# Will this change to a Trainium2 kernel pass its check?

The kernel runs 3 model parts in a row (tinystar, lstm, stablelm) on the 8 cores of one Trainium2 chip. It is written with Tile and Bass and kept as a source tree under src/, which a build step joins into one file. The check builds it, runs it in the instruction-level simulator with the race detector on, and compares the outputs with a reference. The source before the change passes.

## The change

~~~diff
--- a/src/common/arena.py
+++ b/src/common/arena.py
@@ -1,7 +1,7 @@
 import random
 import concourse.bass as bass
 from concourse import mybir
-SBUF_LIMIT = 190 * 1024
+SBUF_LIMIT = 192 * 1024
 BANK_BYTES = 2048
 ALIGN = 64
 WIDTH = {mybir.dt.float32: 4, mybir.dt.int32: 4, mybir.dt.uint32: 4, mybir.dt.bfloat16: 2}
--- a/src/common/exchange.py
+++ b/src/common/exchange.py
@@ -33,9 +33,10 @@
                 self.cc.wait_inc(sem, arrived, acquire=[out])
         return out
     def on_first(self, store):
-        for arm in self.k.tc.SwitchCoreId([ENGINES["SP"]], n=ARMS):
-            if arm.logical % CORES == 0:
-                store()
+        with self.k.tc.issue_after(self.k.stream.last.ins):
+            for arm in self.k.tc.SwitchCoreId([ENGINES["SP"]], n=ARMS):
+                if arm.logical % CORES == 0:
+                    store()
 def slot(buffer, rank):
     return buffer[:, rank] if buffer.space == MemoryType.SB else buffer[rank]
 def route(logical, rank):
--- a/src/common/norm.py
+++ b/src/common/norm.py
@@ -1,4 +1,4 @@
-from src.common.kit import ALU, BF16, F32
+from src.common.kit import ACT, ALU, BF16, F32
 from src.common.arena import Span
 P, STATS, AGGR = 128, 6, 2
 def spans(prefix, width, first, last):
@@ -22,5 +22,8 @@
     nc = k.nc
     for i in range(n):
         s = source(i)
+        if i % 3 == 2:
+            nc.scalar.activation(out=out[:, i, :], in_=ps[:, s * P : (s + 1) * P], func=ACT.Identity, scale=gain[:, i : i + 1], bias=bias[:, i : i + 1])
+            continue
         nc.vector.tensor_scalar(out=out[:, i, :], in0=ps[:, s * P : (s + 1) * P], scalar1=gain[:, i : i + 1], scalar2=bias[:, i : i + 1], op0=ALU.mult, op1=ALU.add)
 
--- a/src/common/stream.py
+++ b/src/common/stream.py
@@ -11,19 +11,21 @@
         self.k, self.next, self.live, self.gate, self.last = k, 0, {}, None, None
     def hold(self, arrived):
         self.gate = arrived
-    def load(self, out, src):
+    def load(self, out, src, queue=None):
         if self.gate is not None:
             self.k.nc.gpsimd.tensor_copy(out=corner(out), in_=corner(self.gate))
             self.gate = None
-        load = self.k.nc.sync.dma_start(out=out, in_=src)
+        load = (queue or self.k.nc.sync).dma_start(out=out, in_=src)
+        if queue is not None:
+            return
         if self.last is not None:
             behind(self.k, load, self.last, "stream order")
         self.last = load
-    def ring(self, name, shape, src):
+    def ring(self, name, shape, src, queue=None):
         tile = self.k.arena.fresh(f"ring{self.next % SLOTS}", shape, BF16)
         self.next += 1
-        for cols, part in src if isinstance(src, list) else [(None, src)]:
-            self.load(tile[:] if cols is None else tile[:, :, cols], part)
+        for cut, part in src if isinstance(src, list) else [(None, src)]:
+            self.load(tile[:] if cut is None else tile[:, cut], part, queue)
         self.live[name] = tile
     def take(self, name):
         return self.live.pop(name)
--- a/src/common/transpose.py
+++ b/src/common/transpose.py
@@ -2,4 +2,7 @@
 def blocks(k, out, src, n):
     for i in range(n):
         k.nc.tensor.transpose(out[:, i * P : (i + 1) * P], src[:, i * P : (i + 1) * P], k.consts.ident[:])
+def spread_blocks(k, out, src, n):
+    for i in range(n):
+        k.nc.tensor.transpose(out[:, i * P : (i + 1) * P], src[:].rearrange("p (f n) -> p n f", n=n)[:, i, :], k.consts.ident[:])
 
--- a/src/lstm/start.py
+++ b/src/lstm/start.py
@@ -15,11 +15,11 @@
         first, count = first + n, count - n
     return out
 def own_block(k):
-    a, mine = k.arena, bass.ds(k.pid % SOURCE_K, 1)
+    a, mine = k.arena, bass.ds(k.nc.gpsimd.partition_id() % SOURCE_K, 1)
     own = a.tile("l_x_own")[:].rearrange("p (i c j) -> p i c j", c=CORES, j=RUN)
-    k.nc.sync.dma_start(out=own[:, 0], in_=a.tile("l_xT1")[:, :, mine, :].rearrange("p c k j -> p c (k j)"))
+    k.nc.gpsimd.dma_start(out=own[:, 0], in_=a.tile("l_xT1")[:, :, mine, :].rearrange("p c k j -> p c (k j)"))
     for i in range(2):
-        k.nc.sync.dma_start(out=own[:, 1 + i], in_=a.tile("l_xT2")[:, :, i, mine, :].rearrange("p c k j -> p c (k j)"))
+        k.nc.gpsimd.dma_start(out=own[:, 1 + i], in_=a.tile("l_xT2")[:, :, i, mine, :].rearrange("p c k j -> p c (k j)"))
 def state(k):
     a, nc = k.arena, k.nc
     ps = a.bank(7, [P, K + 2, SEQS], BF16)
--- a/src/schedule.py
+++ b/src/schedule.py
@@ -8,7 +8,7 @@
 from src.stablelm import inputs as s_inputs, load as s_load, plan as s_plan, project as s_project, qkv as s_qkv, rope, score, soft, value
 from src.stablelm.config import CHUNKS, EARLY
 from src.tinystar import attend, ffn, finish, load as t_load, plan as t_plan, project as t_project, qkv as t_qkv
-from src.tinystar.config import LAYERS
+from src.tinystar.config import LAYERS, P, RUN
 STAGES = ["setup"] + [f"t{i}.{s}" for i in range(LAYERS) for s in ("norm", "qkv", "attend", "proj", "ffn")]
 STAGES += ["hand"] + [f"l{s}" for s in range(STEPS)] + ["sscore", "ssoft", "svalue", "sproj", "end"]
 def all_spans():
@@ -17,15 +17,16 @@
     names = " ".join("abc"[: len(tile.shape) - lead])
     return tile[:].rearrange(f"p r {names} -> p r ({names})") if len(tile.shape) > 3 else tile[:]
 def tinystar(k, ahead):
-    t_load.weights(k, 0, "kv")
-    t_load.tokens(k)
+    x_in = t_load.tokens(k)
+    t_load.weights(k, 0, "kv", k.nc.scalar)
+    k.stream.hold(x_in[P - RUN :])
     t_load.weights(k, 0, "q")
     t_load.vectors(k)
     t_load.mask(k)
     t_load.blanks(k)
     with k.exchange.session({f"kv{i}": k.arena.tile(f"t_kv_all{i}")[:] for i in range(LAYERS)}):
         for layer in range(LAYERS):
-            hT = t_qkv.normed(k, layer, "g_a", "b_a", 7)
+            hT = t_qkv.normed(k, layer, 0, 7, x_in if layer == 0 else None)
             every = t_qkv.keys_values(k, layer, hT)
             k.stream.hold(every)
             for part in ("o", "up"):
@@ -44,7 +45,7 @@
                     t_load.weights(k, 1, part)
                 s_load.weights(k)
             t_project.attention_out(k, layer, mixT)
-            hT = t_qkv.normed(k, layer, "g_m", "b_m", 5)
+            hT = t_qkv.normed(k, layer, 1, 5)
             ffn.ffn(k, layer, hT)
             if layer == 0:
                 ahead.turn(0)
@@ -72,10 +73,10 @@
                 l_project.step_rows(k, s - 1, states[s])
             between.step(s, states)
             if s == 0:
-                y0_all = k.exchange.to_first("y0", y0[:])
-            if s == 4:
-                finish.store(k, y0_all)
+                between.y0 = k.exchange.to_first("y0", y0[:])
         l_project.step_rows(k, STEPS - 1, states[STEPS])
+QKV_BLOCKS = {3: (0, 2), 4: (2, 8), 5: (8, 12), 6: (12, 16)}
+SCORED_EARLY = 3
 class Between:
     def __init__(self, k):
         self.k, self.raw = k, {}
@@ -96,28 +97,24 @@
             s_inputs.gather(k)
         if s == 3:
             self.hT = s_qkv.normed(k)
-        if s == 4:
             self.ps = s_qkv.start(k)
-        if 4 <= s < 6:
-            s_qkv.products(k, self.ps, self.hT, range(8 * (s - 4), 8 * (s - 3)))
-        if s == 5:
+        if s in QKV_BLOCKS:
+            s_qkv.products(k, self.ps, self.hT, range(*QKV_BLOCKS[s]))
+        if s == 6:
             self.qkv = s_qkv.rows(k, self.ps)
             rope.turn(k, self.qkv)
             score.new_key(k, self.qkv)
-        if s == 6:
             self.qd, self.ps = score.columns(k, self.qkv), score.start(k)
-        if s >= 6:
-            for c in range(2 * (s - 6), 2 * (s - 5)):
+        if s == 7:
+            for c in range(SCORED_EARLY):
                 score.past(k, self.ps, self.qd, c)
-        self.turn(EARLY + s - 1)
+        if s >= 1:
+            self.turn(EARLY + s - 2)
 def stablelm(k, begun):
-    for c in range(4, CHUNKS):
+    for c in range(SCORED_EARLY, CHUNKS):
         score.past(k, begun.ps, begun.qd, c)
     sT = score.stored(k, begun.ps)
-    for c in range(EARLY + STEPS, 2 * CHUNKS):
-        begun.load(c)
     p = soft.softmax(k, sT)
-    s_load.out_weight(k)
     new_ps = value.new_part(k, begun.qkv)
     pd, ps = value.columns(k, p), value.start(k)
     for c in range(CHUNKS):
@@ -138,7 +135,11 @@
     last |= {"y2": k.arena.tile("s_y2_all")[:], "mixT": flat(k.arena.tile("s_mixT_all"), 2)}
     with k.exchange.session(last):
         parts = [l_project.send(k, n) for n in range(len(PARTS))]
-        stablelm(k, begun)
+        for c in range(EARLY + STEPS, 2 * CHUNKS):
+            begun.load(c)
+        s_load.out_weight(k)
+        finish.store(k, begun.y0)
         for n, every in enumerate(parts):
             l_project.store(k, n, every)
+        stablelm(k, begun)
 
--- a/src/stablelm/config.py
+++ b/src/stablelm/config.py
@@ -11,6 +11,7 @@
 SCALE, EPS = 0.125, 1e-6
 CHUNK = 16
 CHUNKS = SEQS // CHUNK
+RAWS = 3
 TURN = 4
 EARLY = 3
 
--- a/src/stablelm/load.py
+++ b/src/stablelm/load.py
@@ -1,6 +1,6 @@
 from src.common.kit import U32
 from src.common.params import Params
-from src.stablelm.config import CHUNK, K, LO, OWN_WIDTH, P, ROT, TURN
+from src.stablelm.config import CHUNK, K, LO, OWN_WIDTH, P, RAWS, ROT, TURN
 def vectors(k):
     rows = lambda name: k.ins[f"stablelm_{name}"].rearrange("(n p) -> n p", p=P)
     k.params["s"] = Params(k, "s", [(n, K, [(rows(n), 0, 0)]) for n in ("g_a", "b_a")], bank=6)
@@ -19,7 +19,7 @@
     view = k.ins[f"stablelm_{name}_past"].rearrange("b h (s l) e -> (h s) b (l e)", l=LO)
     return view[:, chunk * CHUNK : (chunk + 1) * CHUNK, :]
 def keys(k, chunk):
-    raw = k.arena.fresh(f"s_raw{chunk % 2}")
+    raw = k.arena.fresh(f"s_raw{chunk % RAWS}")
     k.stream.load(raw[:], cache(k, "k", chunk))
     return raw
 def turn(k, chunk, raw):
--- a/src/stablelm/plan.py
+++ b/src/stablelm/plan.py
@@ -1,7 +1,7 @@
 from src.common import norm, params
 from src.common.arena import Span
 from src.common.kit import BF16, CORES, F32
-from src.stablelm.config import CHUNK, CHUNKS, EARLY, HALF, HEAD, HI, K, LO, OWN, OWN_WIDTH, P, PAST, ROT, SEQS, WIDTH
+from src.stablelm.config import CHUNK, CHUNKS, EARLY, HALF, HEAD, HI, K, LO, OWN, OWN_WIDTH, P, PAST, RAWS, ROT, SEQS, WIDTH
 PARAM_ROWS = 2 * K
 def spans():
     z = "end"
@@ -34,7 +34,7 @@
     ]
     come = ["t0.ffn", "t0.ffn", "t1.ffn"] + [f"l{s}" for s in range(8)] + ["sscore"] * (2 * CHUNKS - EARLY - 8)
     out += [Span(f"s_k{i}", [P, CHUNK, LO * HEAD], BF16, come[i], "sscore") for i in range(CHUNKS)]
-    out += [Span(f"s_raw{i}", [P, CHUNK, LO * HEAD], BF16, "t0.attend", "l5") for i in range(2)]
+    out += [Span(f"s_raw{i}", [P, CHUNK, LO * HEAD], BF16, "t0.attend" if i < 2 else "t1.ffn", "l6") for i in range(RAWS)]
     out += [Span(f"s_v{i}", [P, CHUNK, LO * HEAD], BF16, come[CHUNKS + i], "svalue") for i in range(CHUNKS)]
     return out
 
--- a/src/tinystar/load.py
+++ b/src/tinystar/load.py
@@ -4,19 +4,24 @@
 from src.common.params import Params
 from src.tinystar import peak
 from src.tinystar.config import BLOCKS, CHUNKS, DOWN_ROWS, HEAD, HIDDEN, KH, KW, LAYERS, MASKED, P, RUN, UP_COLS, WIDTH
+NORMS = ("g_a", "b_a", "g_m", "b_m")
 def tokens(k):
     a, nc = k.arena, k.nc
     x_in = a.tile("t_x_in")
     view = k.ins["tinystar_x"].rearrange("(i c j) d -> i c j d", i=BLOCKS, c=CORES)
     for i in range(BLOCKS):
         nc.scalar.dma_start(out=x_in[RUN * i : RUN * (i + 1), :], in_=view[i, bass.ds(k.pid_act, 1), :, :].rearrange("c j d -> (c j) d"))
-    nc.vector.tensor_copy(a.tile("t_x")[:], x_in[:])
+    nc.gpsimd.tensor_copy(a.tile("t_x")[:], x_in[:])
+    return x_in
 def vectors(k):
     rows = lambda name: k.ins[f"tinystar_{name}"].rearrange("l (n p) -> (l n) p", p=P)
-    entries = [(n, LAYERS * KW, [(rows(n), 0, 0)]) for n in ("g_a", "b_a", "b_q", "g_m", "b_m")]
-    entries += [("b_up", LAYERS * KH, [(rows("b_up"), 0, 0)])]
+    entries = [("b_q", LAYERS * KW, [(rows("b_q"), 0, 0)]), ("b_up", LAYERS * KH, [(rows("b_up"), 0, 0)])]
     entries += [("b_kv", LAYERS, [(k.ins["tinystar_b_k"], 0, 0), (k.ins["tinystar_b_v"], 0, HEAD)])]
     k.params["t"] = Params(k, "t", entries, bank=7)
+    raw, cols = k.arena.tile("t_norms_in"), k.arena.tile("t_norms")
+    for i, name in enumerate(NORMS):
+        k.nc.scalar.dma_start(out=raw[:, i], in_=k.ins[f"tinystar_{name}"].rearrange("l (p k) -> p l k", p=P))
+    k.nc.gpsimd.tensor_copy(cols[:], raw[:])
     bias = k.arena.tile("t_bias")
     for i, name in enumerate(("b_o", "b_down")):
         src = k.ins[f"tinystar_{name}"].rearrange("l d -> (l d)").unsqueeze(0)
@@ -32,18 +37,20 @@
     k.nc.gpsimd.memset(k.arena.tile("t_qz")[:], 0.0)
     k.nc.gpsimd.memset(k.arena.tile("t_values")[:], 1.0)
     peak.constants(k)
-def weights(k, layer, part):
+def weights(k, layer, part, queue=None):
     w = lambda name: k.ins[f"tinystar_w_{name}"][layer]
     by_k = lambda ap: ap.rearrange("(k p) n -> p k n", p=P)
+    by_p = lambda ap: ap.rearrange("(p k) n -> p k n", p=P)
     s = k.stream
     if part == "kv":
-        s.ring(f"kv{layer}", [P, KW, P], [(slice(0, HEAD), by_k(w("k"))), (slice(HEAD, P), by_k(w("v")))])
+        s.ring(f"kv{layer}", [P, 2, KW, HEAD], [(0, by_p(w("k"))), (1, by_p(w("v")))], queue)
     if part in ("q", "o"):
+        view = (by_p if part == "q" else by_k)(w(part))
         for half in range(2):
-            s.ring(f"{part}{layer}{half}", [P, KW // 2, WIDTH], by_k(w(part))[:, half * KW // 2 : (half + 1) * KW // 2, :])
+            s.ring(f"{part}{layer}{half}", [P, KW // 2, WIDTH], view[:, half * KW // 2 : (half + 1) * KW // 2, :])
     if part == "up":
         for i in range(HIDDEN // UP_COLS):
-            s.ring(f"up{layer}{i}", [P, KW, UP_COLS], by_k(w("up"))[:, :, i * UP_COLS : (i + 1) * UP_COLS])
+            s.ring(f"up{layer}{i}", [P, KW, UP_COLS], by_p(w("up"))[:, :, i * UP_COLS : (i + 1) * UP_COLS])
     if part == "down":
         for i in range(KH // DOWN_ROWS):
             s.ring(f"down{layer}{i}", [P, DOWN_ROWS, WIDTH], by_k(w("down"))[:, i * DOWN_ROWS : (i + 1) * DOWN_ROWS, :])
--- a/src/tinystar/plan.py
+++ b/src/tinystar/plan.py
@@ -5,7 +5,7 @@
 from src.tinystar.config import BLOCKS, CHUNKS, KH, KW, LAYERS, P, RUN, WIDTH
 from src.tinystar.mix import SUMMED
 FIRST, LAST, END = "t0.norm", "t1.ffn", "hand"
-PARAM_ROWS = 5 * LAYERS * KW + LAYERS * KH + LAYERS
+PARAM_ROWS = LAYERS * KW + LAYERS * KH + LAYERS
 def spans():
     a, z = "setup", LAST
     out = norm.spans("t", WIDTH, FIRST, z) + params.spans("t", PARAM_ROWS, a, "t0.norm", z)
@@ -15,6 +15,8 @@
         Span("t_core", [P, 1], F32, a, a),
         Span("t_order", [P, CHUNKS, RUN], F32, a, a),
         Span("t_mask", [P, CHUNKS, RUN], BF16, a, z),
+        Span("t_norms_in", [P, 4, LAYERS, KW], BF16, a, "t0.norm"),
+        Span("t_norms", [P, 4, LAYERS, KW], F32, a, z),
         Span("t_bias", [1, 2 * LAYERS * WIDTH], BF16, a, z),
         Span("t_hT", [P, KW, P], BF16, FIRST, z),
         Span("t_qz", [P, KW, 2, P], BF16, a, z),
--- a/src/tinystar/qkv.py
+++ b/src/tinystar/qkv.py
@@ -1,21 +1,21 @@
 from src.common import norm, transpose
 from src.common.kit import ALU, BF16, F32
 from src.tinystar.config import BLOCKS, CHUNKS, EPS, HEAD, KW, NORM_CHUNK, P, RUN, WIDTH
-def normed(k, layer, gain, bias, bank):
+def normed(k, layer, which, bank, x=None):
     a = k.arena
-    unit = norm.centre(k, "t", a.tile("t_x")[:], WIDTH, EPS, NORM_CHUNK)
+    unit = norm.centre(k, "t", (x or a.tile("t_x"))[:], WIDTH, EPS, NORM_CHUNK)
     ps = a.bank(bank, [P, WIDTH], BF16)
-    transpose.blocks(k, ps, unit, KW)
-    hT = a.fresh("t_hT")
-    p = k.params["t"]
-    norm.gain_bias(k, hT, ps, p.col(gain, layer * KW, KW), p.col(bias, layer * KW, KW), KW)
+    transpose.spread_blocks(k, ps, unit, KW)
+    hT, cols = a.fresh("t_hT"), a.tile("t_norms")
+    norm.gain_bias(k, hT, ps, cols[:, 2 * which, layer], cols[:, 2 * which + 1, layer], KW)
     return hT
 def keys_values(k, layer, hT):
     nc, a = k.nc, k.arena
     w = k.stream.take(f"kv{layer}")
     ps = a.bank(2, [P, P])
     for i in range(KW):
-        nc.tensor.matmul(ps[:], lhsT=w[:, i, :], rhs=hT[:, i, :], start=i == 0, stop=i == KW - 1)
+        for n in range(2):
+            nc.tensor.matmul(ps[n * HEAD : (n + 1) * HEAD, :], lhsT=w[:, n, i, :], rhs=hT[:, i, :], start=i == 0, stop=i == KW - 1)
     mine = a.fresh("t_kv")
     nc.vector.tensor_scalar(out=mine[:], in0=ps[:], scalar1=k.params["t"].col("b_kv", layer, 1), scalar2=None, op0=ALU.add)
     return k.exchange.gather(f"kv{layer}", mine[:])
~~~

## Review

The diff moves loads, stores and turns in src/schedule.py, including finish.store, begun.load and the stablelm call. What order of loads, turns, holds and exchanges did the source have before the change, from tinystar down to the end of the file?

~~~text
$ cat -n src/schedule.py | sed -n '12,91p'
12	STAGES = ["setup"] + [f"t{i}.{s}" for i in range(LAYERS) for s in ("norm", "qkv", "attend", "proj", "ffn")]
13	STAGES += ["hand"] + [f"l{s}" for s in range(STEPS)] + ["sscore", "ssoft", "svalue", "sproj", "end"]
14	def all_spans():
15	    return consts.spans("setup", "end") + stream.spans("setup", "t1.ffn") + t_plan.spans() + l_plan.spans() + s_plan.spans()
16	def flat(tile, lead):
17	    names = " ".join("abc"[: len(tile.shape) - lead])
18	    return tile[:].rearrange(f"p r {names} -> p r ({names})") if len(tile.shape) > 3 else tile[:]
19	def tinystar(k, ahead):
20	    t_load.weights(k, 0, "kv")
21	    t_load.tokens(k)
22	    t_load.weights(k, 0, "q")
23	    t_load.vectors(k)
24	    t_load.mask(k)
25	    t_load.blanks(k)
26	    with k.exchange.session({f"kv{i}": k.arena.tile(f"t_kv_all{i}")[:] for i in range(LAYERS)}):
27	        for layer in range(LAYERS):
28	            hT = t_qkv.normed(k, layer, "g_a", "b_a", 7)
29	            every = t_qkv.keys_values(k, layer, hT)
30	            k.stream.hold(every)
31	            for part in ("o", "up"):
32	                t_load.weights(k, layer, part)
33	            qz = t_qkv.queries(k, layer, hT)
34	            keys, values = t_qkv.spread(k, every)
35	            if layer == 0:
36	                ahead.load(0)
37	                ahead.load(1)
38	            else:
39	                l_load.weights(k)
40	            mixT = attend.attend(k, qz, keys, values)
41	            t_load.weights(k, layer, "down")
42	            if layer == 0:
43	                for part in ("kv", "q"):
44	                    t_load.weights(k, 1, part)
45	                s_load.weights(k)
46	            t_project.attention_out(k, layer, mixT)
47	            hT = t_qkv.normed(k, layer, "g_m", "b_m", 5)
48	            ffn.ffn(k, layer, hT)
49	            if layer == 0:
50	                ahead.turn(0)
51	                ahead.turn(1)
52	            else:
53	                ahead.load(2)
54	    return finish.rounded(k)
55	def lstm(k, y0, y0T, between):
56	    slots = {n: flat(k.arena.tile(f"l_xT{n[1]}"), 2) for n in ("x1", "x2")}
57	    slots |= {f"state{s}": k.arena.tile(f"l_state{s}")[:] for s in range(1, STEPS + 1)}
58	    slots |= {"x3": k.arena.tile("s_x")[:], "y0": finish.buffer(k)}
59	    with k.exchange.session(slots), by_hand(k, "PE", "DVE", "ACT", "POOL"):
60	        l_start.inputs(k, y0T)
61	        twice = l_start.state(k)
62	        l_start.own_block(k)
63	        k.stream.hold(slots["x2"])
64	        states = [k.arena.tile("l_state0")[:]]
65	        for s in range(STEPS):
66	            if s % PAIR == 0:
67	                banks = l_step.input_parts(k, s)
68	            l_step.state_part(k, s, banks, states[s])
69	            mine, twice = l_step.cell(k, s, banks, twice)
70	            states.append(l_step.spread(k, s, mine))
71	            if s > 0:
72	                l_project.step_rows(k, s - 1, states[s])
73	            between.step(s, states)
74	            if s == 0:
75	                y0_all = k.exchange.to_first("y0", y0[:])
76	            if s == 4:
77	                finish.store(k, y0_all)
78	        l_project.step_rows(k, STEPS - 1, states[STEPS])
79	class Between:
80	    def __init__(self, k):
81	        self.k, self.raw = k, {}
82	    def load(self, chunk):
83	        if chunk < CHUNKS:
84	            self.raw[chunk] = s_load.keys(self.k, chunk)
85	        elif chunk < 2 * CHUNKS:
86	            s_load.values(self.k, chunk - CHUNKS)
87	    def turn(self, chunk):
88	        if chunk < CHUNKS:
89	            s_load.turn(self.k, chunk, self.raw.pop(chunk))
90	    def step(self, s, states):
91	        k = self.k
~~~

The lines showed the old order: chunks 0 and 1 turned after layer 0's ffn, chunk 2 loaded in layer 1, finish.store at step 4 inside the lstm session. What do Between.step and stablelm do per step, and in which session does the end of the file run?

~~~text
$ cat -n src/schedule.py | sed -n '87,146p'
87	    def turn(self, chunk):
88	        if chunk < CHUNKS:
89	            s_load.turn(self.k, chunk, self.raw.pop(chunk))
90	    def step(self, s, states):
91	        k = self.k
92	        if s > 0:
93	            k.stream.hold(states[s])
94	        self.load(EARLY + s)
95	        if s == 2:
96	            s_inputs.gather(k)
97	        if s == 3:
98	            self.hT = s_qkv.normed(k)
99	        if s == 4:
100	            self.ps = s_qkv.start(k)
101	        if 4 <= s < 6:
102	            s_qkv.products(k, self.ps, self.hT, range(8 * (s - 4), 8 * (s - 3)))
103	        if s == 5:
104	            self.qkv = s_qkv.rows(k, self.ps)
105	            rope.turn(k, self.qkv)
106	            score.new_key(k, self.qkv)
107	        if s == 6:
108	            self.qd, self.ps = score.columns(k, self.qkv), score.start(k)
109	        if s >= 6:
110	            for c in range(2 * (s - 6), 2 * (s - 5)):
111	                score.past(k, self.ps, self.qd, c)
112	        self.turn(EARLY + s - 1)
113	def stablelm(k, begun):
114	    for c in range(4, CHUNKS):
115	        score.past(k, begun.ps, begun.qd, c)
116	    sT = score.stored(k, begun.ps)
117	    for c in range(EARLY + STEPS, 2 * CHUNKS):
118	        begun.load(c)
119	    p = soft.softmax(k, sT)
120	    s_load.out_weight(k)
121	    new_ps = value.new_part(k, begun.qkv)
122	    pd, ps = value.columns(k, p), value.start(k)
123	    for c in range(CHUNKS):
124	        value.past(k, ps, pd, c)
125	    mixT = value.mix(k, ps, new_ps)
126	    s_project.output(k, mixT)
127	def run(tc, ctx, kit):
128	    k = kit
129	    k.arena = Arena(tc, ctx, all_spans(), STAGES)
130	    k.stream, k.exchange, k.params = Stream(k), Exchange(k), {}
131	    k.consts = consts.Consts(k)
132	    begun = Between(k)
133	    y0, y0T = tinystar(k, begun)
134	    s_load.vectors(k)
135	    score.clear(k)
136	    lstm(k, y0, y0T, begun)
137	    last = {f"y1{n}": k.arena.tile(f"l_y1_all{n}")[:] for n in range(len(PARTS))}
138	    last |= {"y2": k.arena.tile("s_y2_all")[:], "mixT": flat(k.arena.tile("s_mixT_all"), 2)}
139	    with k.exchange.session(last):
140	        parts = [l_project.send(k, n) for n in range(len(PARTS))]
141	        stablelm(k, begun)
142	        for n, every in enumerate(parts):
143	            l_project.store(k, n, every)
~~~

Step and stablelm showed that the last session already covered stablelm and the l_project stores; finish.store and s_load.out_weight now come ahead of scoring there. From the hunk in src/common/arena.py: how does the arena place spans, and what orders two tiles at the same bytes or bank?

~~~text
$ cat -n src/common/arena.py | sed -n '1,80p'
1	import random
2	import concourse.bass as bass
3	from concourse import mybir
4	SBUF_LIMIT = 190 * 1024
5	BANK_BYTES = 2048
6	ALIGN = 64
7	WIDTH = {mybir.dt.float32: 4, mybir.dt.int32: 4, mybir.dt.uint32: 4, mybir.dt.bfloat16: 2}
8	def per_partition(shape, dtype):
9	    n = WIDTH[dtype]
10	    for d in shape[1:]:
11	        n *= d
12	    return n
13	class Span:
14	    def __init__(self, name, shape, dtype, first, last, at=None):
15	        self.name, self.shape, self.dtype = name, list(shape), dtype
16	        self.first, self.last, self.at = first, last, at
17	        self.bytes = -(-per_partition(shape, dtype) // ALIGN) * ALIGN
18	def lay(order, live):
19	    done, found = [], {}
20	    for s in order:
21	        a, b = live[s.name]
22	        at = s.at or 0
23	        for lo, hi in sorted((found[o.name], found[o.name] + o.bytes) for o in done if live[o.name][0] <= b and a <= live[o.name][1]):
24	            if at + s.bytes <= lo:
25	                break
26	            assert s.at is None or hi <= at, f"{s.name} is pinned on used bytes"
27	            at = max(at, hi)
28	        found[s.name] = at
29	        done.append(s)
30	    return found, max(found[s.name] + s.bytes for s in order)
31	def place(spans, stages):
32	    index = {s: i for i, s in enumerate(stages)}
33	    live = {s.name: (index[s.first], index[s.last]) for s in spans}
34	    shake, best = random.Random(1), None
35	    for n in range(400):
36	        weight = {s.name: s.bytes * shake.uniform(1 - n / 400, 1) for s in spans}
37	        found, top = lay(sorted(spans, key=lambda s: (s.at is None, -weight[s.name], live[s.name][0])), live)
38	        best = min(best or (top, found), (top, found), key=lambda x: x[0])
39	        if best[0] <= SBUF_LIMIT:
40	            return best[1]
41	    raise AssertionError(f"the plan takes {best[0]} bytes of a partition, {SBUF_LIMIT} are there")
42	class Arena:
43	    def __init__(self, tc, ctx, spans, stages):
44	        assert len({s.name for s in spans}) == len(spans), "two spans share a name"
45	        self.spans = {s.name: s for s in spans}
46	        self.offsets = place(spans, stages)
47	        self.sbuf = ctx.enter_context(tc.tile_pool(name="arena", bufs=1))
48	        self.psum = ctx.enter_context(tc.tile_pool(name="banks", bufs=1, space=bass.MemoryType.PSUM))
49	        self.made, self.count = {}, 0
50	    def tile(self, name):
51	        if name not in self.made:
52	            s = self.spans[name]
53	            self.made[name] = self.sbuf.tile(s.shape, s.dtype, name=name, tag=name, offset=self.offsets[name])
54	        return self.made[name]
55	    def fresh(self, name, shape=None, dtype=None):
56	        s = self.spans[name]
57	        self.count += 1
58	        shape, dtype = shape or s.shape, dtype or s.dtype
59	        assert per_partition(shape, dtype) <= s.bytes, f"{name}: {shape} does not fit"
60	        label = f"{name}_{self.count}"
61	        return self.sbuf.tile(list(shape), dtype, name=label, tag=label, offset=self.offsets[name])
62	    def bank(self, number, shape, dtype=mybir.dt.float32):
63	        self.count += 1
64	        n = per_partition(shape, dtype)
65	        assert number * BANK_BYTES + n <= 8 * BANK_BYTES
66	        label = f"bank{number}_{self.count}"
67	        return self.psum.tile(list(shape), dtype, name=label, tag=label, offset=number * BANK_BYTES)
~~~

From the hunk in src/stablelm/plan.py: until which stages do the raw slots, s_k, s_v, the out weight and the other stablelm tiles live, given that the out weight and the last values are now loaded before the scoring in stablelm?

~~~text
$ cat -n src/stablelm/plan.py | sed -n '1,42p'
1	from src.common import norm, params
2	from src.common.arena import Span
3	from src.common.kit import BF16, CORES, F32
4	from src.stablelm.config import CHUNK, CHUNKS, EARLY, HALF, HEAD, HI, K, LO, OWN, OWN_WIDTH, P, PAST, ROT, SEQS, WIDTH
5	PARAM_ROWS = 2 * K
6	def spans():
7	    z = "end"
8	    out = norm.spans("s", HALF, "l3", "l3") + params.spans("s", PARAM_ROWS, "hand", "hand", "l3")
9	    out += [
10	        Span("s_w_qkv", [P, K, 3 * OWN_WIDTH], BF16, "t0.ffn", "l5"),
11	        Span("s_w_o", [P, K, OWN_WIDTH], BF16, "ssoft", z),
12	        Span("s_b_qkv", [1, 3 * OWN_WIDTH], BF16, "hand", "l4"),
13	        Span("s_turn", [P, 2 * ROT], BF16, "hand", "l5"),
14	        Span("s_x", [P, CORES, P], BF16, "hand", z),
15	        Span("s_x_own", [P, OWN_WIDTH], BF16, "l2", z),
16	        Span("s_hT", [P, K, P], BF16, "l3", "l5"),
17	        Span("s_qkv", [P, 3 * OWN_WIDTH], F32, "l5", "svalue"),
18	        Span("s_rot", [P, 4, 2 * OWN, ROT], F32, "l5", "l5"),
19	        Span("s_q", [P, OWN_WIDTH], BF16, "l6", "l6"),
20	        Span("s_prod", [P, OWN_WIDTH], F32, "l5", "l5"),
21	        Span("s_qd", [P, SEQS, 2, OWN], BF16, "hand", "sscore"),
22	        Span("s_new", [P, 8, OWN], F32, "l5", "svalue"),
23	        Span("s_sT", [P, SEQS * OWN], F32, "sscore", "ssoft"),
24	        Span("s_p", [P, LO, OWN, HI], BF16, "ssoft", "svalue"),
25	        Span("s_e", [P, OWN, LO, HI], F32, "ssoft", "ssoft"),
26	        Span("s_pd", [P, SEQS, LO, OWN], BF16, "hand", "svalue"),
27	        Span("s_pv", [P, OWN_WIDTH], BF16, "svalue", "svalue"),
28	        Span("s_mixT", [P, 2, P], BF16, "svalue", "svalue"),
29	        Span("s_mix_half", [P, 2, P], F32, "svalue", "svalue"),
30	        Span("s_odd", [HEAD, SEQS, OWN], F32, "svalue", "svalue"),
31	        Span("s_mixT_all", [P, CORES, 2, P], BF16, "l7", z),
32	        Span("s_y2", [P, OWN_WIDTH], BF16, "sproj", z),
33	        Span("s_y2_all", [P, CORES, OWN_WIDTH], BF16, "l7", z),
34	    ]
35	    come = ["t0.ffn", "t0.ffn", "t1.ffn"] + [f"l{s}" for s in range(8)] + ["sscore"] * (2 * CHUNKS - EARLY - 8)
36	    out += [Span(f"s_k{i}", [P, CHUNK, LO * HEAD], BF16, come[i], "sscore") for i in range(CHUNKS)]
37	    out += [Span(f"s_raw{i}", [P, CHUNK, LO * HEAD], BF16, "t0.attend", "l5") for i in range(2)]
38	    out += [Span(f"s_v{i}", [P, CHUNK, LO * HEAD], BF16, come[CHUNKS + i], "svalue") for i in range(CHUNKS)]
39	    return out
~~~

s_w_qkv, s_hT, s_rot, s_prod and s_turn end at l5 while products, rows and rope now run at step 6, after load(9) of s_v1 from l6; s_w_o begins at ssoft but is loaded before score.past reads s_k until sscore. How does lib/concourse treat a tile placed by offset on a live one?

~~~text
$ grep -rnE 'offset.*(overlap|release|alias)|overlap.*(tile|pool)|released|def release|after release|stale|overwritten|class .*Deadlock|deadlock' lib/concourse
(library or docs, not printed)
~~~

What do the pages in docs say of pool tiles with an offset, and of reads after the next tile?

~~~text
$ grep -rnE 'offset=|explicit offset|same bytes|overlap.*tile|tile.*overlap|older tile|earlier tile|use.after|evict' docs
(library or docs, not printed)
~~~

The docs grep pointed to docs/trainium-docs/programming-models/02-tile.md lines 48 to 65 for tile offsets. What do those lines say of a new tile's first write against earlier users, and of an access to the older tile, such as a score.past read of s_k, traced after that write?

~~~text
$ cat -n docs/trainium-docs/programming-models/02-tile.md | sed -n '46,68p'
(library or docs, not printed)
~~~

Line 48 showed that Tile holds back the first write to a tile placed by offset until each tile already written at those addresses has been used for the last time; where that last use itself depends on the write, this is a cycle. s_rot and s_prod now follow s_v1, and finish.store comes later. Which stages bound t_x_in, the y0 buffer and the lstm tiles?

~~~text
$ grep -rnE 'Span\(f?"[^st]|finish|y0|END|t_x_in|def on_first|def hold|def corner|def by_hand|def behind' src
src/tinystar/plan.py:7:FIRST, LAST, END = "t0.norm", "t1.ffn", "hand"
src/tinystar/plan.py:13:        Span("t_x_in", [P, WIDTH], BF16, a, "t0.norm"),
src/tinystar/plan.py:14:        Span("t_x", [P, WIDTH], F32, a, END),
src/tinystar/plan.py:27:        Span("t_y0", [P, WIDTH], BF16, END, "l7"),
src/tinystar/plan.py:28:        Span("t_y0T", [P, BLOCKS, KW, RUN], BF16, END, END),
src/tinystar/finish.py:6:    y0, y0T = a.tile("t_y0"), a.tile("t_y0T")
src/tinystar/finish.py:7:    nc.vector.tensor_copy(y0[:], a.tile("t_x")[:])
src/tinystar/finish.py:9:    transpose.blocks(k, ps, y0, KW)
src/tinystar/finish.py:12:        (nc.vector.tensor_copy if i != 2 else nc.scalar.copy)(out=y0T[:, i], in_=by_block[:, i])
src/tinystar/finish.py:13:    return y0, y0T
src/tinystar/finish.py:15:    return k.nc.dram_tensor("y0_all", [CORES, P, WIDTH], BF16)[:, :, :]
src/tinystar/load.py:9:    x_in = a.tile("t_x_in")
src/schedule.py:10:from src.tinystar import attend, ffn, finish, load as t_load, plan as t_plan, project as t_project, qkv as t_qkv
src/schedule.py:54:    return finish.rounded(k)
src/schedule.py:55:def lstm(k, y0, y0T, between):
src/schedule.py:58:    slots |= {"x3": k.arena.tile("s_x")[:], "y0": finish.buffer(k)}
src/schedule.py:60:        l_start.inputs(k, y0T)
src/schedule.py:75:                y0_all = k.exchange.to_first("y0", y0[:])
src/schedule.py:77:                finish.store(k, y0_all)
src/schedule.py:133:    y0, y0T = tinystar(k, begun)
src/schedule.py:136:    lstm(k, y0, y0T, begun)
src/common/params.py:6:        Span(f"{group}_rows", [count, P], BF16, first, mid),
src/common/params.py:7:        Span(f"{group}_cols", [P, count], F32, first, last),
src/common/norm.py:6:        Span(f"{prefix}_stats", [P, 8, STATS], F32, first, last),
src/common/norm.py:7:        Span(f"{prefix}_moments", [P, 4], F32, first, last),
src/common/norm.py:8:        Span(f"{prefix}_unit", [P, width], BF16, first, last),
src/common/stream.py:6:    return [Span(f"ring{i}", [128, SLOT_ELEMS], BF16, first, last) for i in range(SLOTS)]
src/common/stream.py:7:def corner(ap):
src/common/stream.py:12:    def hold(self, arrived):
src/common/order.py:3:def by_hand(k, *names):
src/common/order.py:5:def behind(k, later, earlier, why):
src/common/consts.py:6:        Span("ident_f32", [P, P], F32, first, last),
src/common/consts.py:7:        Span("ident", [P, P], BF16, first, last),
src/common/consts.py:8:        Span("ones", [1, P], BF16, first, last),
src/common/consts.py:9:        Span("minus_half", [P, 1], F32, first, last),
src/common/exchange.py:35:    def on_first(self, store):
src/lstm/start.py:5:def inputs(k, y0T):
src/lstm/start.py:6:    k.exchange.gather("x1", y0T[:, 1].rearrange("p k j -> p (k j)"), "R p f -> S p R f")
src/lstm/start.py:7:    k.exchange.gather("x2", y0T[:, 2:4].rearrange("p i k j -> p (i k j)"), "R p f -> S p R f")
src/lstm/plan.py:9:        Span("l_w_in", [P, K, GATES, P], BF16, LOAD, LAST),
(57 lines in all)
~~~

src/tinystar/plan.py line 13 keeps t_x_in through t0.norm, finish.py line 15 puts the y0 buffer in DRAM; lstm span stages were mostly not shown. QKV banks now live from step 3 to step 6, across input_parts at step pairs. Which banks do QKV, input_parts, step_rows, turn and score use?

~~~text
$ grep -rnE 'bank\(|bank=|PAIR|bank, \[|SLOTS =|^def (start|input_parts)' src
src/tinystar/peak.py:6:SLOTS = BLOCKS * CHUNKS
src/tinystar/mix.py:9:    bank = a.bank(6 + pair % 2, [P, 512])
src/tinystar/config.py:6:PAIRS = HEADS // 2
src/tinystar/project.py:7:def start_rows(k, ps, bias):
src/tinystar/project.py:19:    ps = k.arena.bank(0, [P, WIDTH])
src/tinystar/finish.py:8:    ps = a.bank(5, [P, WIDTH], BF16)
src/tinystar/ffn.py:9:    rows = a.bank(6, [P, WIDTH])
src/tinystar/ffn.py:13:        ps = a.bank(c % 4, [P, per, P])
src/tinystar/attend.py:4:from src.tinystar.config import CHUNKS, PAIRS, RUN, SCALE
src/tinystar/attend.py:8:        ps = k.arena.bank(3 * (pair % 2) + b, [128, cols])
src/tinystar/attend.py:26:        for it in range(PAIRS + 3):
src/tinystar/attend.py:27:            if it < PAIRS:
src/tinystar/attend.py:30:            if 0 <= it - 1 < PAIRS:
src/tinystar/attend.py:33:            if 0 <= it - 2 < PAIRS:
src/tinystar/attend.py:35:            if 0 <= it - 3 < PAIRS:
src/tinystar/load.py:19:    k.params["t"] = Params(k, "t", entries, bank=7)
src/tinystar/qkv.py:7:    ps = a.bank(bank, [P, WIDTH], BF16)
src/tinystar/qkv.py:16:    ps = a.bank(2, [P, P])
src/tinystar/qkv.py:25:    ps = a.bank(0, [P, KW, P])
src/tinystar/qkv.py:44:    ps = a.bank(3, [P, BLOCKS, CHUNKS, HEAD], BF16)
src/schedule.py:7:from src.lstm.config import PAIR, PARTS, STEPS
src/schedule.py:66:            if s % PAIR == 0:
src/common/params.py:21:        ps = a.bank(bank, [P, total], BF16)
src/common/arena.py:62:    def bank(self, number, shape, dtype=mybir.dt.float32):
src/lstm/step.py:2:from src.lstm.config import BANKS, F, G, I, K, O, P, PAIR, SEQS, SOURCE_K
src/lstm/step.py:4:def input_parts(k, s):
src/lstm/step.py:7:        ps = a.bank(b, [P, len(gates), PAIR * SEQS])
src/lstm/step.py:12:                for piece, count in rows(k, i % SOURCE_K, s * SEQS, PAIR * SEQS):
src/lstm/step.py:18:    at = s % PAIR * SEQS
src/lstm/config.py:11:PAIR = 2
src/lstm/start.py:25:    ps = a.bank(7, [P, K + 2, SEQS], BF16)
src/lstm/project.py:4:    ps = a.bank(3, [SEQS, P])
src/stablelm/soft.py:6:    ps, new, e, p = a.bank(4, [P, OWN, PAST]), a.tile("s_new"), a.tile("s_e"), a.tile("s_p")
src/stablelm/config.py:9:PAIR = HEAD // 2
src/stablelm/score.py:2:from src.stablelm.config import CHUNK, CHUNKS, HEAD, HI, LO, OWN, OWN_WIDTH, P, PAIR, SEQS
src/stablelm/score.py:15:    ps = a.bank(6, [P, 2, SEQS], BF16)
src/stablelm/score.py:20:        rows = slice(PAIR * h, PAIR * (h + 1))
src/stablelm/score.py:23:def start(k):
src/stablelm/score.py:24:    return k.arena.bank(7, [P, SEQS, OWN])
src/stablelm/project.py:5:    ps, w = a.bank(4, [P, OWN_WIDTH]), a.tile("s_w_o")
(48 lines in all)
~~~

PSUM: score.start takes bank 7 and columns bank 6, input_parts takes its numbers from BANKS; the eight unprinted lines leave the QKV and turn banks open. From the on_first hunk in src/common/exchange.py: which engine and semaphore send, wait and store, and does the moved finish.store keep its acquire?

~~~text
$ cat -n src/common/exchange.py | sed -n '1,52p'
1	from contextlib import contextmanager
2	from concourse.bass import MemoryType
3	from concourse.libnrt import CoreAddress, get_dma_mask_from_physical
4	from concourse.replica_groups import logical_to_physical_core_id
5	from src.common.kit import CORES
6	from src.common.order import ENGINES
7	ARMS = 128
8	GROUPS = [list(range(CORES))]
9	class Exchange:
10	    def __init__(self, k):
11	        self.k, self.cc, self.slots = k, None, {}
12	    @contextmanager
13	    def session(self, slots):
14	        with self.k.tc.collective(replica_groups=GROUPS, shared_outs=list(slots.values()), sems=len(slots)) as cc:
15	            self.cc, self.slots = cc, {n: (ap, sem) for (n, ap), sem in zip(slots.items(), cc.sems)}
16	            yield
17	        self.cc, self.slots = None, {}
18	    def gather(self, name, mine, pattern="R p f -> S p R f"):
19	        out, sem = self.slots[name]
20	        inc = self.cc.remote_dma_broadcast_einops(out, mine, remote_sem=sem, repeat=pattern)
21	        self.cc.wait_inc(sem, inc, acquire=[out])
22	        return out
23	    def to_first(self, name, mine):
24	        out, sem = self.slots[name]
25	        self.k.nc.scalar.dma_start(out=slot(out, 0), in_=mine)
26	        arrived = sum(bin(route(r, r)[1]).count("1") for r in range(1, CORES))
27	        for arm in self.k.tc.SwitchCoreId([ENGINES["POOL"]], n=ARMS):
28	            rank = arm.logical % CORES
29	            if rank:
30	                first, mask = route(arm.logical, rank)
31	                self.cc.remote_dma(slot(out, rank), mine, remote_sem=sem, pid=first.pnc, routing_id=first.rid, dma_engine_mask=mask)
32	            else:
33	                self.cc.wait_inc(sem, arrived, acquire=[out])
34	        return out
35	    def on_first(self, store):
36	        for arm in self.k.tc.SwitchCoreId([ENGINES["SP"]], n=ARMS):
37	            if arm.logical % CORES == 0:
38	                store()
39	def slot(buffer, rank):
40	    return buffer[:, rank] if buffer.space == MemoryType.SB else buffer[rank]
41	def route(logical, rank):
42	    here, there = logical_to_physical_core_id(logical, 0), logical_to_physical_core_id(logical - rank, 0)
43	    return CoreAddress.from_physical(there), get_dma_mask_from_physical(here, there)
~~~

Lines 23 to 38 put to_first's wait_inc call, with acquire on the buffer (in DRAM for y0), in an arm of a POOL switch and each store in an SP switch, now issued after the last stream load, that of s_w_o. The switch is traced ahead of stablelm's scoring: what do docs say of SwitchCoreId, issue_after and work across such a block?

~~~text
$ grep -rnE 'issue_after|SwitchCoreId' docs
(library or docs, not printed)
~~~

Step 6 puts POOL's hold copy for s_v1 ahead of products, rows and rope: which src/stablelm lines use gpsimd, s_rot, s_prod, s_turn and s_hT, and which banks do QKV and turn take?

~~~text
$ grep -rnE 'gpsimd|s_rot|s_prod|s_turn|s_hT|s_w_qkv|bank\(|matmul\(' src/stablelm
src/stablelm/soft.py:6:    ps, new, e, p = a.bank(4, [P, OWN, PAST]), a.tile("s_new"), a.tile("s_e"), a.tile("s_p")
src/stablelm/score.py:4:    k.nc.gpsimd.memset(k.arena.tile("s_qd")[:], 0.0)
src/stablelm/score.py:5:    k.nc.gpsimd.memset(k.arena.tile("s_pd")[:], 0.0)
src/stablelm/score.py:8:    prod = a.tile("s_prod")
src/stablelm/score.py:15:    ps = a.bank(6, [P, 2, SEQS], BF16)
src/stablelm/score.py:24:    return k.arena.bank(7, [P, SEQS, OWN])
src/stablelm/score.py:30:            k.nc.tensor.matmul(ps[:, s, :], lhsT=keys[:, b, par, :], rhs=qd[:, s, par, :], start=par == 0, stop=par == 1)
src/stablelm/project.py:5:    ps, w = a.bank(4, [P, OWN_WIDTH]), a.tile("s_w_o")
src/stablelm/project.py:7:        nc.tensor.matmul(ps[:], lhsT=mixT[:, i // 2, i % 2, :], rhs=w[:, i, :], start=i == 0, stop=i == K - 1)
src/stablelm/rope.py:7:    spread = lambda at: a.tile("s_turn")[:, at : at + ROT].unsqueeze(1).to_broadcast([P, 2 * OWN, ROT])
src/stablelm/rope.py:8:    cos, sin, t = spread(0), spread(ROT), a.tile("s_rot")
src/stablelm/plan.py:10:        Span("s_w_qkv", [P, K, 3 * OWN_WIDTH], BF16, "t0.ffn", "l5"),
src/stablelm/plan.py:13:        Span("s_turn", [P, 2 * ROT], BF16, "hand", "l5"),
src/stablelm/plan.py:16:        Span("s_hT", [P, K, P], BF16, "l3", "l5"),
src/stablelm/plan.py:18:        Span("s_rot", [P, 4, 2 * OWN, ROT], F32, "l5", "l5"),
src/stablelm/plan.py:20:        Span("s_prod", [P, OWN_WIDTH], F32, "l5", "l5"),
src/stablelm/value.py:6:    ps, pd = a.bank(7, [P, LO, SEQS], BF16), a.tile("s_pd")
src/stablelm/value.py:19:    ps = a.bank(6, [P, 2, SEQS], BF16)
src/stablelm/value.py:24:    return k.arena.bank(4, [P, SEQS, 2, OWN])
src/stablelm/value.py:31:            k.nc.tensor.matmul(ps[:, s], lhsT=v[:, b, pair * P : (pair + 1) * P], rhs=pd[:, s, cols, :], start=pair == 0, stop=pair == 1)
src/stablelm/load.py:11:        s.load(a.tile("s_turn")[:, i * ROT : (i + 1) * ROT], k.ins[f"stablelm_{name}"].to_broadcast([P, ROT]))
src/stablelm/load.py:15:        k.stream.load(k.arena.tile("s_w_qkv")[:, :, i * OWN_WIDTH : (i + 1) * OWN_WIDTH], src)
src/stablelm/qkv.py:8:    ps = a.bank(6, [P, HALF], BF16)
src/stablelm/qkv.py:10:    hT, p = a.tile("s_hT"), k.params["s"]
src/stablelm/qkv.py:14:    ps, bias = k.arena.bank(4, [P, 3 * OWN_WIDTH]), k.arena.tile("s_b_qkv")
src/stablelm/qkv.py:16:        k.nc.tensor.matmul(ps[:, lo:hi], lhsT=k.consts.ones[:], rhs=bias[:, lo:hi], start=True, stop=False)
src/stablelm/qkv.py:19:    w = k.arena.tile("s_w_qkv")
src/stablelm/qkv.py:22:            k.nc.tensor.matmul(ps[:, lo:hi], lhsT=hT[:, i, :], rhs=w[:, i, lo:hi], start=False, stop=i == K - 1)
~~~

src/stablelm/qkv.py lines 8 and 14 put normed on bank 6 and QKV on bank 4, 3072 bytes if OWN_WIDTH is 256; gpsimd shows only in score.py's memsets; load.turn printed no bank. The offsets of s_v1, s_rot and s_prod stay open, as do input_parts' BANKS and the 192 KiB plan's room. Does the changed kernel pass the check?

## Verdict

1. Raw slots: the change turns chunk s+1 at step s from step 1 on and loads chunk s+3 into slot s mod 3. Slot s's earlier chunk s was turned at step s-1, or after layer 0's ffn, so each refill waits for a finished reader. Chunk 7's turn at step 6 fits the new l6 end.
2. s_w_o starts at ssoft while s_k ends at sscore, and its load is now traced first. Where it shares bytes with an s_k, the Tile page, line 48, makes its first write wait for that tile's last use; scoring then needs no later SP work among the lines read, so this costs time.
3. Step 6 now runs products, rows and rope after load(9). If s_v1 lies on s_w_qkv or s_hT, the load waits for PE; src/stablelm prints no gpsimd beyond score.py lines 4 and 5. If s_rot or s_prod lies on s_v1, a cycle follows. No offsets were read: this risk weighs most and stays open; the 24 KiB-class s_w_qkv is likely where s_v1 lands.
4. QKV lives on bank 4 upward through steps 3 to 6; step_rows uses bank 3, normed and columns 6, score 7. BANKS of input_parts was not read, so it is open.
5. finish.store reads DRAM (finish.py line 15), named in acquire at exchange.py line 33.
6. Open too: the room at 192 KiB, the split kv matmul, and own_block on POOL. These likely hold.

Forecast: passes.

## The check

~~~text
tile_stack_tinystar_lstm_stablelm.py: 38 modules, 1184 lines
Relative error of output 0 in the simulator: 4.514e-03
Relative error of output 1 in the simulator: 4.790e-03
Relative error of output 2 in the simulator: 5.901e-03
1 passed
~~~

## What the pass rests on

The check passed with output errors of 4.514e-03 to 5.901e-03, so no open hazard fired; the reason is not shown. The third raw slot, RAWS = 3 in the diff, matches the turn that lags two chunks. On which engine or queue does turn read its raw tile, and is it ordered behind the stream?

~~~text
$ cat -n src/stablelm/load.py | sed -n '1,45p'
1	from src.common.kit import U32
2	from src.common.params import Params
3	from src.stablelm.config import CHUNK, K, LO, OWN_WIDTH, P, RAWS, ROT, TURN
4	def vectors(k):
5	    rows = lambda name: k.ins[f"stablelm_{name}"].rearrange("(n p) -> n p", p=P)
6	    k.params["s"] = Params(k, "s", [(n, K, [(rows(n), 0, 0)]) for n in ("g_a", "b_a")], bank=6)
7	    a, s = k.arena, k.stream
8	    for i, name in enumerate("qkv"):
9	        s.load(a.tile("s_b_qkv")[:, i * OWN_WIDTH : (i + 1) * OWN_WIDTH], k.ins[f"stablelm_b_{name}"].unsqueeze(0))
10	    for i, name in enumerate(("cos", "sin")):
11	        s.load(a.tile("s_turn")[:, i * ROT : (i + 1) * ROT], k.ins[f"stablelm_{name}"].to_broadcast([P, ROT]))
12	def weights(k):
13	    for i, name in enumerate("qkv"):
14	        src = k.ins[f"stablelm_w_{name}"].rearrange("(k p) n -> p k n", p=P)
15	        k.stream.load(k.arena.tile("s_w_qkv")[:, :, i * OWN_WIDTH : (i + 1) * OWN_WIDTH], src)
16	def out_weight(k):
17	    k.stream.load(k.arena.tile("s_w_o")[:], k.ins["stablelm_w_o"].rearrange("(k p) n -> p k n", p=P))
18	def cache(k, name, chunk):
19	    view = k.ins[f"stablelm_{name}_past"].rearrange("b h (s l) e -> (h s) b (l e)", l=LO)
20	    return view[:, chunk * CHUNK : (chunk + 1) * CHUNK, :]
21	def keys(k, chunk):
22	    raw = k.arena.fresh(f"s_raw{chunk % RAWS}")
23	    k.stream.load(raw[:], cache(k, "k", chunk))
24	    return raw
25	def turn(k, chunk, raw):
26	    out = k.arena.tile(f"s_k{chunk}")
27	    for b in range(0, CHUNK, TURN):
28	        flat = lambda t: t[:, b : b + TURN, :].rearrange("p b f -> p (b f)").bitcast(U32)
29	        k.nc.vector.transpose(out=flat(out), in_=flat(raw))
30	def values(k, chunk):
31	    k.stream.load(k.arena.tile(f"s_v{chunk}")[:], cache(k, "v", chunk))
~~~

turn reads raw with nc.vector.transpose, line 29, outside stream order. The change also stretches the QKV product over steps 3 to 6, across step_rows on bank 3. Which engine writes bank 3 in src/lstm/project.py, and who reads it?

~~~text
$ cat -n src/lstm/project.py | sed -n '1,40p'
1	from src.lstm.config import K, NEXT_ROWS, P, PARTS, SEQS
2	def step_rows(k, s, state):
3	    nc, a = k.nc, k.arena
4	    ps = a.bank(3, [SEQS, P])
5	    nc.tensor.matmul(ps[:], lhsT=k.consts.ones[:, :SEQS], rhs=a.tile("l_b_o")[:], start=True, stop=False)
6	    nc.tensor.matmul(ps[:], lhsT=a.tile("l_x_own")[:, s * SEQS : (s + 1) * SEQS], rhs=k.consts.ident[:], start=False, stop=False)
7	    for i in range(K):
8	        nc.tensor.matmul(ps[:], lhsT=state[:, i, :], rhs=a.tile("l_w_o")[:, i, :], start=False, stop=i == K - 1)
9	    nc.vector.tensor_copy(a.tile("l_y1")[:, s, :], ps[:])
10	    at, count = s * SEQS, min(SEQS, NEXT_ROWS - s * SEQS)
11	    if count > 0:
12	        nc.vector.tensor_copy(a.tile("l_next")[at : at + count, :], ps[0:count, :])
13	def send(k, part):
14	    first, last = PARTS[part]
15	    y1 = k.arena.tile("l_y1")[:, first:last, :].rearrange("p s n -> p (s n)")
16	    return k.exchange.to_first(f"y1{part}", y1)
17	def store(k, part, every):
18	    first, last = PARTS[part]
19	    view = k.outs[1].rearrange("(s p) (c n) -> p c s n", p=SEQS, n=P)
20	    def rows():
21	        for s in range(first, last):
22	            k.nc.sync.dma_start(out=view[:, :, s, :], in_=every[:, :, (s - first) * P : (s - first + 1) * P])
23	    k.exchange.on_first(rows)
~~~

The read of src/lstm/project.py is to show both sides of bank 3. For src/stablelm/qkv.py, where line 14 allocates bank 4 by an earlier grep: which engine reads the QKV bank in rows, and what does products need before it can run?

~~~text
$ cat -n src/stablelm/qkv.py | sed -n '1,32p'
1	from src.common import norm, transpose
2	from src.common.kit import BF16
3	from src.stablelm.config import EPS, HALF, K, KHALF, OWN_WIDTH, P
4	CUTS = ((0, 512), (512, 3 * OWN_WIDTH))
5	def normed(k):
6	    a = k.arena
7	    unit = norm.centre(k, "s", a.tile("s_x")[:].rearrange("p c f -> p (c f)"), HALF, EPS, 512)
8	    ps = a.bank(6, [P, HALF], BF16)
9	    transpose.blocks(k, ps, unit, KHALF)
10	    hT, p = a.tile("s_hT"), k.params["s"]
11	    norm.gain_bias(k, hT, ps, p.col("g_a"), p.col("b_a"), K, lambda i: i % KHALF)
12	    return hT
13	def start(k):
14	    ps, bias = k.arena.bank(4, [P, 3 * OWN_WIDTH]), k.arena.tile("s_b_qkv")
15	    for lo, hi in CUTS:
16	        k.nc.tensor.matmul(ps[:, lo:hi], lhsT=k.consts.ones[:], rhs=bias[:, lo:hi], start=True, stop=False)
17	    return ps
18	def products(k, ps, hT, blocks):
19	    w = k.arena.tile("s_w_qkv")
20	    for i in blocks:
21	        for lo, hi in CUTS:
22	            k.nc.tensor.matmul(ps[:, lo:hi], lhsT=hT[:, i, :], rhs=w[:, i, lo:hi], start=False, stop=i == K - 1)
23	def rows(k, ps):
24	    out = k.arena.tile("s_qkv")
25	    for lo, hi in CUTS:
26	        k.nc.vector.tensor_copy(out[:, lo:hi], ps[:, lo:hi])
27	    return out
~~~

The read of src/stablelm/qkv.py is to show the reader of the QKV bank. A cycle through bank 3 could come from the traced order of PE, or of DVE, inside the lstm session, which src/schedule.py line 59 wraps in by_hand: what does src/common/order.py do with the named engines?

~~~text
$ cat -n src/common/order.py | sed -n '1,20p'
1	from concourse import mybir
2	ENGINES = {"PE": mybir.EngineType.PE, "DVE": mybir.EngineType.DVE, "ACT": mybir.EngineType.Activation, "POOL": mybir.EngineType.Pool, "SP": mybir.EngineType.SP}
3	def by_hand(k, *names):
4	    return k.tc.manual_schedule(engines={ENGINES[n] for n in names})
5	def behind(k, later, earlier, why):
6	    info = mybir.DependencyInfo(mybir.DependencyClass.NoSync, mybir.DependencyReason.DATA)
7	    k.tc.add_manual_dep(later.ins, earlier.ins.name, info, reason=why)
~~~

by_hand calls tc.manual_schedule for its engines, PE among them; step_rows writes bank 3 on PE (line 5), and rows reads the QKV bank on DVE (line 26) after the last products. If QKV starts on bank 3 instead of bank 4, does the traced PE order close a cycle of waits?

The change keeps the QKV sums open from start at step 3 to rows at step 6, while step_rows writes bank 3 in each step between. Bank 4 in src/stablelm/qkv.py line 14 keeps the two apart. On bank 3, the matmul of step_rows at step 4 must wait until rows at step 6 has read the QKV tile; rows needs products, which stand behind that matmul on PE, whose order by_hand fixes. Tile's scheduler should find no way on and refuse the build with a deadlock.

~~~diff
--- a/src/stablelm/qkv.py
+++ b/src/stablelm/qkv.py
@@ -11,7 +11,7 @@
     norm.gain_bias(k, hT, ps, p.col("g_a"), p.col("b_a"), K, lambda i: i % KHALF)
     return hT
 def start(k):
-    ps, bias = k.arena.bank(4, [P, 3 * OWN_WIDTH]), k.arena.tile("s_b_qkv")
+    ps, bias = k.arena.bank(3, [P, 3 * OWN_WIDTH]), k.arena.tile("s_b_qkv")
     for lo, hi in CUTS:
         k.nc.tensor.matmul(ps[:, lo:hi], lhsT=k.consts.ones[:], rhs=bias[:, lo:hi], start=True, stop=False)
     return ps
~~~

The build stops with a deadlock from Tile's scheduler: the bank 3 tile of step_rows at step 4 waits for the release of the QKV tile, whose remaining products stand behind it on PE. The simulator likely never starts.

~~~text
tile_stack_tinystar_lstm_stablelm.py: 38 modules, 1184 lines
E   concourse.bass_interp.DeadlockException: Deadlock detected!
E   Tile bank3_239_2470 (needed by I-2471, InstMatmult from src/lstm/project.py:5) is waiting for a slot of tag 'bank3_239' (without tag= or offset=, a tile's tag is its name) of pool 'banks' (bufs=1); live tiles on the bytes of that tag's free slots: bank3_232_2344.
E   If tiles on the same bytes must be live at the same time, give one of them other bytes, for example with offset= or a larger ring window.
Core 0 deadlocked waiting for tile slot bank3_239_2470 (space=PSUM, bytes=262144, tag=Some("bank3_239_banks_102")) in I-2471
(cores stuck: [0]; every core's waits and its program are in check.log)
1 failed
~~~

## Why

The changed kernel passed. It keeps the QKV sums of src/stablelm/qkv.py on a tile that starts at bank 4, open from start at step 3 to rows at step 6, while step_rows in src/lstm/project.py writes bank 3. With only that bank number set to 3, the build deadlocked: the matmul of project.py line 5 waited for a slot on bytes held by bank3_232_2344, likely the QKV tile. Its remaining products were traced behind that matmul on PE, and the copies of rows behind the copy of step_rows on DVE; by_hand names both engines, and the message does not separate the two orders. No run isolates the raw slots, the early s_w_o load or the 192 KiB limit.

In these runs, QKV sums open across step_rows held on bank 4 beside its bank 3, and the build deadlocked when both started on bank 3.

Read before the verdict: src/schedule.py:12-91, src/schedule.py:87-146, src/common/arena.py:1-80, src/stablelm/plan.py:1-42, docs/trainium-docs/programming-models/02-tile.md:46-68, src/common/exchange.py:1-52.
